# Will this change to a Trainium2 kernel pass its check?

The kernel runs 3 model parts in a row (pythia1b, helium, granmoe) on the 8 cores of one Trainium2 chip. It is written with Tile and Bass and kept as a source tree under src/, which a build step joins into one file. The check builds it, runs it in the instruction-level simulator with the race detector on, and compares the outputs with a reference. The source before the change passes.

## The change

~~~diff
--- a/src/granmoe/attend.py
+++ b/src/granmoe/attend.py
@@ -49,7 +49,7 @@
         k.release(bank, ready)
 def mix(k, bank):
     k.bank(bank)
-    k.hold(k.pe, k.values_made)
+    k.hold(k.pe, *k.values_made)
     out, p = k.a.f32(bank, P, 48), k.a["g_p"]
     for pair in range(PAIRS):
         for lane in range(LANES):
--- a/src/granmoe/prepare.py
+++ b/src/granmoe/prepare.py
@@ -34,13 +34,13 @@
     k.keys_repeated = k.done("pool", k.pool.tensor_copy(k.a["keys_t"][:, :, PAST:], k.a["keys_t"][:, :, : COLUMNS - PAST]))
 def clear_parts(k):
     k.parts_cleared = k.done("dve", k.dve.memset(k.a["recv_z"], 0.0))
-def sort_values(k, lanes):
-    k.hold(k.dve, k.loaded["v_stage"])
-    if LANES - 1 in lanes:
-        k.settle("dve", k.dve.memset(k.a["v_past"][64 : NEW + 1, LANES - 1, :], 0.0))
-    for lane in lanes:
-        source = k.a["v_stage"].rearrange("p b (l e) -> p l b e", l=LANES)[:, lane]
-        k.values_made = k.done("dve", k.dve.tensor_copy(k.a["v_past"][:ROWS, lane].rearrange("p (b e) -> p b e", b=SEQS), source))
+def clear_new_value(k):
+    k.value_cleared = k.settle("dve", k.dve.memset(k.a["v_past"][64 : NEW + 1, LANES - 1, :], 0.0))
+def sort_values(k, engine, lane):
+    on, copy = (k.dve, k.dve.tensor_copy) if engine == "dve" else (k.act, k.act.copy)
+    k.hold(on, k.loaded["v_stage"], k.value_cleared)
+    source = k.a["v_stage"].rearrange("p b (l e) -> p l b e", l=LANES)[:, lane]
+    return k.done(engine, copy(k.a["v_past"][:ROWS, lane].rearrange("p (b e) -> p b e", b=SEQS), source))
 def _turned(k, w, out):
     by_cos, by_sin = (k.a["f_tmp"][:, n, :].rearrange("p (d h e) -> p d h e", d=TILES, h=2) for n in range(2))
     k.hold(k.dve, k.now("dve"))
--- a/src/helium/body.py
+++ b/src/helium/body.py
@@ -3,12 +3,11 @@
 from src.granmoe import prepare
 from src.helium import down, gate_up, norm
 from src.pythia1b import finish
-SORT_AT = {4: (0, 1), 5: (2, 3)}
 def gate_and_up(k):
     k.act.preload_act_table_set("natural_log_exp_and_others")
     k.joined, k.squared = [None] * 7, [None, None]
     k.hold(k.act, arrival(k, "y"), sent(k, "part_b"))
-    k.h_in_ready += [norm.scale_input(k, d) for d in range(4, 16)]
+    k.h_in_ready += [norm.scale_input(k, d) for d in range(len(k.h_in_ready), 16)]
     for half in range(2):
         norm.squares(k, half)
     for f in range(7):
@@ -20,8 +19,7 @@
         gate_up.join(k, f, banks, gated, upped)
         if f == 1:
             k.piece_b = rows_from_tiles(k, "own_b", "piece_b", 6, "dve", k.folded_b)
-        if f in SORT_AT:
-            prepare.sort_values(k, SORT_AT[f])
+            prepare.clear_new_value(k)
     k.gate_up_done = k.now("pe")
 def down_first(k):
     prepare.clear_parts(k)
--- a/src/pythia1b/second.py
+++ b/src/pythia1b/second.py
@@ -14,11 +14,12 @@
         mlp.gelu(k, f, 0, f % 4, mlp.up(k, f, 0, f % 4))
     k.up_done = k.now("pe")
 def down_first_half(k):
+    k.h_in_ready = []
     for d in range(16):
         bank = d % 4
-        if d == 14:
+        if d in (13, 15):
             k.hold(k.dve, arrival(k, "y"))
-            k.h_in_ready = [norm.scale_input(k, n) for n in range(4)]
+            k.h_in_ready += [norm.scale_input(k, len(k.h_in_ready)) for _ in range(5)]
         mlp.keep_part(k, d, "send_a", bank, mlp.down(k, d, 0, bank))
     k.parts_a = (k.now("act"), k.now("dve"))
     k.down_a_done = k.now("pe")
--- a/src/schedule.py
+++ b/src/schedule.py
@@ -38,9 +38,9 @@
     projections = load.projections(k)
     k.stream.feed(projections[:1], k.loaded["x0"])
     k.stream.feed(projections[1:2], k.loaded["x1"])
-    k.stream.feed(projections[2:] + load.up(k))
+    k.stream.feed(projections[2:])
     vectors.load_rest(k)
-    k.stream.feed(load.out(k) + g_load.projections(k) + g_load.past(k, "k_past", "k_past"))
+    k.stream.feed(load.up(k) + load.out(k) + g_load.projections(k) + g_load.past(k, "k_past", "k_past"))
     prompt.front(k)
     prompt.projections(k)
     up = h_load.up_low(k) + h_load.up_high(k)
@@ -52,11 +52,12 @@
     exchange.scatter_parts(k, "part_b", "send_b", "recv_b", *k.parts_b)
     second.turn_keys(k)
     exchange.signal(k, "turned", k.keys_read)
+    k.stream.feed(up[1:2], arrival(k, "part_b"), exchange.sent(k, "part_b"))
     prepare.repeat_keys(k)
     k.folded_b = finish.fold(k, 1, "b", 4)
     exchange.gather(k, "y", exchange.flat(k.a["own_b"]), k.a["recv_y"], k.folded_b, arrival(k, "turned"))
     second.up_first_half(k)
-    k.stream.feed(up[1:] + h_load.down(k), arrival(k, "y"), exchange.sent(k, "y"), k.up_done)
+    k.stream.feed(up[2:] + h_load.down(k), arrival(k, "y"), exchange.sent(k, "y"), k.up_done)
     second.down_first_half(k)
     k.stream.feed(g_load.past(k, "v_past", "v_stage") + g_load.output(k), k.down_a_done)
     exchange.scatter_parts(k, "part_a", "send_a", "recv_a", *k.parts_a)
@@ -68,7 +69,9 @@
     exchange.gather(k, "x", k.a["send_x"], k.a["recv_x"], k.shared, k.parts_cleared)
     h_body.down_lane(k, 0)
     exchange.scatter_lane(k, "part_h0", "send_h", 0, "recv_h0", *k.parts_h, arrival(k, "gated"))
+    k.values_made = [prepare.sort_values(k, engine, lane) for engine, lane in (("dve", 0), ("dve", 1), ("act", 2))]
     h_body.down_lane(k, 1)
+    k.values_made.append(prepare.sort_values(k, "act", 3))
     exchange.scatter_lane(k, "part_h1", "send_h", 1, "recv_h1", *k.parts_h)
     k.piece_a = rows_from_tiles(k, "own_a", "piece_a", 3, "act", k.folded_a)
     exchange.to_root(k, [exchange.rows_job(k, "rows_a", "piece_a", "rows_a", k.piece_a)])
~~~

## Review

The change moves stream feeds, splits the value sort between dve and act, and scales the norm input at other points. What order does src/schedule.py give to feeds and exchanges around the changed lines?

~~~text
$ cat -n src/schedule.py | sed -n '1,80p'
1	from src.common import consts, exchange, store, vectors
2	from src.common.exchange import arrival
3	from src.common.fold import rows_from_tiles
4	from src.granmoe import body as g_body
5	from src.granmoe import finish as g_finish
6	from src.granmoe import load as g_load
7	from src.granmoe import prepare, project
8	from src.helium import body as h_body
9	from src.helium import load as h_load
10	from src.pythia1b import finish, load, prompt, second
11	def run(k):
12	    with k.open("constants", ends=("pool",)):
13	        consts.emit(k)
14	        prepare.constants(k)
15	    with k.open("stack") as section:
16	        layer_one(k)
17	        layer_two(k)
18	        layer_three(k)
19	        section.finish("w_o w_down", k.down_a_done)
20	        section.finish("x w_v w_q w_k h_a h_m", k.up_done)
21	        section.finish("w_gate", k.gate_up_done)
22	        store.rows_landed(k, section, "rows_b", "rows_b")
23	        section.finish("rows_a", k.piece_a)
24	    store.prompt_rows(k, 1, "rows_b")
25	    with k.open("rows") as section:
26	        store.rows_landed(k, section, "rows_a", "rows_a")
27	    store.prompt_rows(k, 0, "rows_a")
28	    with k.open("final"):
29	        g_finish.fold(k, 1)
30	        exchange.all_sent(k)
31	    store.decoded(k)
32	    with k.open("last") as section:
33	        store.rows_landed(k, section, "rows_h", "rows_h")
34	    store.helium_rows(k)
35	def layer_one(k):
36	    vectors.load_gains(k)
37	    k.stream.feed(load.prompt(k))
38	    projections = load.projections(k)
39	    k.stream.feed(projections[:1], k.loaded["x0"])
40	    k.stream.feed(projections[1:2], k.loaded["x1"])
41	    k.stream.feed(projections[2:] + load.up(k))
42	    vectors.load_rest(k)
43	    k.stream.feed(load.out(k) + g_load.projections(k) + g_load.past(k, "k_past", "k_past"))
44	    prompt.front(k)
45	    prompt.projections(k)
46	    up = h_load.up_low(k) + h_load.up_high(k)
47	    k.stream.feed(h_load.gate(k) + up[:1], k.k_filled)
48	    prompt.attention_and_up(k)
49	    k.hold(k.pool, k.softmax_done)
50	    project.clear(k)
51	    prompt.down_second_half(k)
52	    exchange.scatter_parts(k, "part_b", "send_b", "recv_b", *k.parts_b)
53	    second.turn_keys(k)
54	    exchange.signal(k, "turned", k.keys_read)
55	    prepare.repeat_keys(k)
56	    k.folded_b = finish.fold(k, 1, "b", 4)
57	    exchange.gather(k, "y", exchange.flat(k.a["own_b"]), k.a["recv_y"], k.folded_b, arrival(k, "turned"))
58	    second.up_first_half(k)
59	    k.stream.feed(up[1:] + h_load.down(k), arrival(k, "y"), exchange.sent(k, "y"), k.up_done)
60	    second.down_first_half(k)
61	    k.stream.feed(g_load.past(k, "v_past", "v_stage") + g_load.output(k), k.down_a_done)
62	    exchange.scatter_parts(k, "part_a", "send_a", "recv_a", *k.parts_a)
63	def layer_two(k):
64	    h_body.gate_and_up(k)
65	    exchange.to_root(k, [exchange.rows_job(k, "rows_b", "piece_b", "rows_b", k.piece_b, arrival(k, "part_a"))])
66	    exchange.signal(k, "gated", k.gate_up_done)
67	    h_body.down_first(k)
68	    exchange.gather(k, "x", k.a["send_x"], k.a["recv_x"], k.shared, k.parts_cleared)
69	    h_body.down_lane(k, 0)
70	    exchange.scatter_lane(k, "part_h0", "send_h", 0, "recv_h0", *k.parts_h, arrival(k, "gated"))
71	    h_body.down_lane(k, 1)
72	    exchange.scatter_lane(k, "part_h1", "send_h", 1, "recv_h1", *k.parts_h)
73	    k.piece_a = rows_from_tiles(k, "own_a", "piece_a", 3, "act", k.folded_a)
74	    exchange.to_root(k, [exchange.rows_job(k, "rows_a", "piece_a", "rows_a", k.piece_a)])
75	def layer_three(k):
76	    g_body.decode(k)
77	    z = ("z", [(lambda rank: k.a["recv_z"][:, rank, :], k.a["g_part"])], (k.part_z,))
78	    exchange.to_root(k, [z, exchange.rows_job(k, "rows_h", "piece_h", "rows_h", k.piece_h)])
~~~

Lines 35-74 of src/schedule.py give the old order: up[1:] and the helium down weights wait for y, its sends and k.up_done; the change sends up[1:2] early behind part_b and its sends. Which files make up the whole of src/, so that the memory layout and the other readers of the changed tiles can be opened by name?

~~~text
$ wc -l src/*
    1 src/NAME
  206 src/build.py
   64 src/common/arena.py
   30 src/common/consts.py
   62 src/common/exchange.py
   19 src/common/fold.py
   35 src/common/kit.py
   16 src/common/norms.py
   71 src/common/order.py
   12 src/common/shapes.py
   14 src/common/store.py
   20 src/common/stream.py
   47 src/common/vectors.py
   77 src/granmoe/attend.py
   19 src/granmoe/body.py
   14 src/granmoe/config.py
   22 src/granmoe/finish.py
   14 src/granmoe/load.py
   37 src/granmoe/plan.py
   65 src/granmoe/prepare.py
   53 src/granmoe/project.py
   38 src/helium/body.py
    5 src/helium/config.py
   23 src/helium/down.py
   12 src/helium/finish.py
   32 src/helium/gate_up.py
   18 src/helium/load.py
   24 src/helium/norm.py
   23 src/helium/plan.py
   24 src/main.py
   50 src/pythia1b/attend.py
    8 src/pythia1b/config.py
   30 src/pythia1b/finish.py
   19 src/pythia1b/load.py
   42 src/pythia1b/mlp.py
   27 src/pythia1b/norm.py
   50 src/pythia1b/plan.py
   39 src/pythia1b/project.py
   75 src/pythia1b/prompt.py
   27 src/pythia1b/rope.py
   24 src/pythia1b/second.py
   27 src/pythia1b/spread.py
   78 src/schedule.py
 1593 total
~~~

The list showed the files of src/. It did not show the memory placements, which lie likely in the plan.py files. What exactly do hold, done, settle and bank do in src/common/kit.py?

~~~text
$ cat -n src/common/kit.py | sed -n '1,35p'
1	from concourse import mybir
2	from src.common.order import ENGINES, Bank, Count, Section, hold
3	from src.common.stream import Stream
4	ALU = mybir.AluOpType
5	ACT = mybir.ActivationFunctionType
6	class Kit:
7	    def __init__(self, tc, arena, ins, outs):
8	        self.tc, self.nc, self.a, self.ins, self.outs = tc, tc.nc, arena, ins, outs
9	        self.pe, self.act, self.dve = tc.nc.tensor, tc.nc.scalar, tc.nc.vector
10	        self.pool, self.sp = tc.nc.gpsimd, tc.nc.sync
11	        self.counts = {name: Count(self, "count_" + name) for name in ENGINES}
12	        self.banks = [Bank(b) for b in range(8)]
13	        self.section, self.seen = None, {}
14	        self.stream = Stream(self)
15	        self.small = {name: Count(self, "small_" + name, step=16) for name in ("gains", "rest")}
16	        self.loaded, self.ports = {}, {}
17	    def all_counts(self):
18	        return [*self.counts.values(), *self.stream.slots, *self.small.values()]
19	    def open(self, name, ends=("pe", "act", "dve")):
20	        return Section(self, name, ends)
21	    def hold(self, engine, *marks):
22	        hold(self, engine, marks)
23	    def done(self, engine, inst):
24	        return self.counts[engine].mark(inst)
25	    def settle(self, engine, inst):
26	        mark = self.done(engine, inst)
27	        self.hold(getattr(self, engine), mark)
28	        return mark
29	    def now(self, engine):
30	        return self.counts[engine].now()
31	    def bank(self, number):
32	        self.hold(self.pe, *self.banks[number].free)
33	        self.banks[number].free = ()
34	    def release(self, number, *marks):
35	        self.banks[number].free += marks
~~~

Lines 25-28 of kit.py show settle holding the same engine. Whether two live tiles share bytes is decided by the plans. Where does src/pythia1b/plan.py put the weights of the first layer, and until which phase?

~~~text
$ cat -n src/pythia1b/plan.py | sed -n '1,50p'
1	from src.common.arena import BF16, F32
2	from src.common.shapes import HALF, OWN, P, T, TILES
3	BUFFERS = [
4	    ("x", "w1", 0, (P, 3, 2048), BF16, "front", "front"),
5	    ("w_v", "w1", 12288, (P, 2, 2048), BF16, "front", "qk"),
6	    ("w_q", "w1", 20480, (P, 2, 2048), BF16, "front", "qk"),
7	    ("w_k", "w1", 28672, (P, 2, 2048), BF16, "front", "qk"),
8	    ("h_a", "w1", 36864, (P, TILES, T), BF16, "front", "qk"),
9	    ("h_m", "w1", 49152, (P, TILES, T), BF16, "front", "up"),
10	    ("w_up", "w2", 0, (P, 2, 8192), BF16, "front", "up"),
11	    ("w_o", "w3", 0, (P, 2, 2048), BF16, "front", "down_a"),
12	    ("w_down", "w3", 8192, (P, 8, 2048), BF16, "front", "down_a"),
13	    ("hid", "act", 0, (P, 8, T), BF16, "attend", "down_a"),
14	    ("q_t", "act", 6144, (P, 2, T), BF16, "qk", "attend"),
15	    ("k_t", "act", 7680, (P, 2, T), BF16, "qk", "attend"),
16	    ("junk", "act", 12288, (P, 2048), BF16, "front", "front"),
17	    ("v_r", "act", 13824, (P, 3, OWN), BF16, "qk", "attend"),
18	    ("probs", "act", 11520, (P, 3, T), BF16, "attend", "attend"),
19	    ("probs_t", "act", 9216, (P, 3, T), BF16, "attend", "attend"),
20	    ("mix_t", "act", 15360, (P, 2, T), BF16, "attend", "down_a"),
21	    ("rope_tab", "act", 16896, (64, 2, T), BF16, "front", "attend"),
22	    ("rope_tmp", "act", 18432, (64, 2, T), F32, "qk", "attend"),
23	    ("send_b", "act", 21504, (P, TILES, HALF), BF16, "down_b", "fold"),
24	    ("recv_b", "act", 27648, (P, 8, 2 * HALF), BF16, "down_b", "fold"),
25	    ("send_a", "act", 6144, (P, TILES, HALF), BF16, "down_a", "gate_up"),
26	    ("recv_a", "act", 33792, (P, 8, 2 * HALF), BF16, "down_b", "gate_up"),
27	    ("own_b", "act", 12288, (P, 2, HALF), BF16, "fold", "hdown"),
28	    ("own_a", "act", 13440, (P, 2, HALF), BF16, "fold", "gate_up"),
29	    ("fold_tmp", "act", 20480, (P, HALF), F32, "fold", "gate_up"),
30	    ("recv_y", "act", 39936, (P, 8, 2 * HALF), BF16, "down_b", "decode"),
31	    ("piece_b", "act", 16896, (96, 2, OWN), BF16, "fold", "gate_up"),
32	    ("piece_a", "act", 17920, (96, 2, OWN), BF16, "fold", "gate_up"),
33	    ("x_own", "act", 66176, (96, 4, OWN), BF16, "front", "gate_up"),
34	    ("rows_b", "w3", 0, (96, 2, 2048), BF16, "fold", "gate_up"),
35	    ("rows_a", "w3", 8192, (96, 2, 2048), BF16, "fold", "gate_up"),
36	    ("gains", "const", 0, (P, 88), F32, "front", "final"),
37	    ("rows_ln", "const", 4096, (8, 1024), BF16, "front", "front"),
38	    ("rows_rms", "const", 6144, (12, OWN), BF16, "front", "front"),
39	    ("bias_raw", "const", 864, (P, 20), BF16, "front", "final"),
40	    ("bias", "const", 928, (P, 20), F32, "front", "final"),
41	    ("stats", "const", 1024, (P, 2, 4, 6), F32, "front", "front"),
42	    ("moments", "const", 1312, (P, 2, 2), F32, "front", "front"),
43	    ("norm_scale", "const", 1344, (P, 3), F32, "front", "front"),
44	    ("act_sums", "const", 1376, (P, 4), F32, "front", "front"),
45	    ("row_max", "const", 1408, (P, 3, 2), F32, "front", "attend"),
46	    ("row_sum", "const", 1440, (P, 3, 2), F32, "front", "attend"),
47	    ("trig_raw", "const", 1472, (P, 3, 2, 32), BF16, "front", "front"),
48	]
49	GAIN_A, BIAS_A, GAIN_M, BIAS_M, GAIN_H, GAIN_G = 0, 16, 32, 48, 64, 80
50	B_Q, B_K, B_V, B_UP, B_O, B_DOWN, B_OUT = 0, 2, 4, 6, 14, 16, 18
~~~

The value sort writes v_past from v_stage, and the norm input has its own tile. Where does src/granmoe/plan.py place v_stage and v_past, and what shares their bytes?

~~~text
$ cat -n src/granmoe/plan.py | sed -n '1,37p'
1	from src.common.arena import BF16, F32
2	from src.common.shapes import P
3	from src.granmoe.config import COLUMNS, HEAD, LANES, NEW, PADDED, PAIRS, ROWS, SEQS, TILES
4	SMALL = 8192
5	BUFFERS = [
6	    ("k_past", "act", 36864, (ROWS, SEQS, LANES * HEAD), BF16, "front", "up"),
7	    ("v_stage", "w3", 28672, (ROWS, SEQS, LANES * HEAD), BF16, "gate_up", "gate_up"),
8	    ("v_past", "w3", 16384, (NEW + 1, LANES, SEQS * HEAD), BF16, "gate_up", "decode"),
9	    ("g_wq", "act", 49152, (P, TILES, 2 * HEAD), BF16, "front", "attend"),
10	    ("g_wk", "act", 51200, (P, TILES, HEAD), BF16, "front", "attend"),
11	    ("g_wv", "act", 52224, (P, TILES, HEAD), BF16, "front", "attend"),
12	    ("f_tmp", "act", 53248, (P, 2, TILES * HEAD), F32, "front", "attend"),
13	    ("g_wo", "w2", 28672, (P, 2, 1024), BF16, "gate_up", "final"),
14	    ("keys_t", "act", 49152, (P, PAIRS, COLUMNS), BF16, "up", "decode"),
15	    ("f_q", "act", 57984, (P, TILES, 2, 2 * HEAD), BF16, "front", "decode"),
16	    ("f_k", "act", 62080, (P, TILES, 2 * HEAD), BF16, "front", "decode"),
17	    ("f_v", "act", 64128, (P, TILES, 2 * HEAD), BF16, "front", "decode"),
18	    ("recv_z", "w1", 45056, (P, 8, 256), BF16, "hdown", "final"),
19	    ("g_trig", "const", 3264, (P, 2, 32), BF16, "front", "final"),
20	    ("parity", "const", 2816, (P, PAIRS, 2, 2), F32, "front", "final"),
21	    ("pick_new", "const", 3008, (NEW + 1, P), BF16, "front", "final"),
22	    ("g_x", "const", 3392, (P, TILES, PADDED), BF16, "up", "decode"),
23	    ("g_sq", "w1", SMALL + 512, (P, TILES, SEQS), BF16, "hdown", "decode"),
24	    ("g_root", "w1", SMALL + 896, (P, SEQS), F32, "hdown", "decode"),
25	    ("g_mask", "w1", SMALL + 992, (P, PAIRS, 2, 2), F32, "hdown", "decode"),
26	    ("g_q", "w1", SMALL + 1184, (P, PAIRS, 2, 2), BF16, "hdown", "decode"),
27	    ("g_ktmp", "w1", SMALL + 1280, (P, PAIRS, 2), F32, "hdown", "decode"),
28	    ("g_v", "w1", SMALL + 1376, (P, SEQS), F32, "hdown", "decode"),
29	    ("g_top", "w1", SMALL + 1472, (P, 2, 48), F32, "hdown", "decode"),
30	    ("g_diff", "w1", SMALL + 1856, (P, LANES, 48), F32, "hdown", "decode"),
31	    ("g_p", "w1", SMALL + 2624, (P, LANES, 48), BF16, "hdown", "decode"),
32	    ("g_tmp", "w1", SMALL + 3008, (P, 3, 48), F32, "hdown", "decode"),
33	    ("g_mix", "const", 3904, (P, 16, 2, 2), BF16, "up", "decode"),
34	    ("g_part", "w1", SMALL + 3584, (P, 256), BF16, "hdown", "decode"),
35	    ("g_rows", "w1", SMALL + 4096, (P, 256), F32, "hdown", "final"),
36	    ("g_out", "w1", SMALL + 5120, (P, 256), BF16, "hdown", "final"),
37	]
~~~

The plans show v_past and v_stage over w_down. Hazard beside them: the new list in second.py reads len of k.h_in_ready while that list is still unextended. Which tile index does scale_input in src/helium/norm.py take, and on which engine does it write h_in?

~~~text
$ cat -n src/helium/norm.py | sed -n '1,24p'
1	from src.common.kit import ACT, ALU
2	from src.common.norms import inverse_root
3	from src.common.shapes import CORES, HALF, P
4	from src.helium.config import WIDTH
5	from src.pythia1b.plan import GAIN_H
6	def scale_input(k, d):
7	    i, j = divmod(d, 2)
8	    y, gain = k.a["recv_y"][:, i, j * HALF : (j + 1) * HALF], k.a["gains"][:, GAIN_H + d : GAIN_H + d + 1]
9	    return k.done("dve", k.dve.tensor_scalar(k.a["h_in"][:, d, :], y, gain, None, ALU.mult))
10	def squares(k, half):
11	    cores = slice(4 * half, 4 * half + 4)
12	    y = k.a["recv_y"][:, cores, :].rearrange("p r (j t) -> p r j t", j=2)
13	    sq = k.a["h_sq"][:, cores]
14	    k.hold(k.dve, k.done("act", k.act.activation(sq, y, ACT.Square)))
15	    k.squared[half] = k.done("dve", k.dve.tensor_tensor(sq[:, :, 0, :], sq[:, :, 0, :], sq[:, :, 1, :], ALU.add))
16	def root(k, bank):
17	    k.bank(bank)
18	    out = k.a.f32(bank, P, HALF)
19	    for r in range(CORES):
20	        k.hold(k.pe, k.squared[r // 4])
21	        last = k.pe.matmul(out, k.a["ones"], k.a["h_sq"][:, r, 0, :], start=r == 0, stop=r == CORES - 1)
22	    k.hold(k.act, k.done("pe", last))
23	    k.root_ready = inverse_root(k, k.a["h_root"], out, WIDTH, k.a["eps"])
24	    k.release(bank, k.root_ready)
~~~

If some tiles of h_in are left unwritten, a reader must exist to make it fire. Line 21 of kit.py shows that hold takes marks one by one. How do the matmuls of src/helium/gate_up.py read h_in, on which marks do they wait, and which engine runs join, ahead of the moved memset?

~~~text
$ cat -n src/helium/gate_up.py | sed -n '1,32p'
1	from src.common.kit import ACT, ALU
2	from src.common.shapes import HALF, TILES, by_tile
3	from src.helium.config import tile_rows
4	def tile_of(k, name, d):
5	    block = d // 2
6	    if name == "w_gate":
7	        return by_tile(k.a[name])[:, d, :], k.loaded[f"w_gate{block // 2}"]
8	    if block < 5:
9	        return by_tile(k.a["h_up_lo"])[:, d, :], k.loaded[f"h_up_lo{int(block > 1)}"]
10	    return by_tile(k.a["h_up_hi"])[:, d - 10, :], k.loaded["h_up_hi0"]
11	def product(k, name, f, bank):
12	    rows = tile_rows(f)
13	    k.bank(bank)
14	    out = k.a.f32(bank, rows, HALF)
15	    for d in range(TILES):
16	        w, loaded = tile_of(k, name, d)
17	        k.hold(k.pe, k.h_in_ready[d], loaded)
18	        last = k.pe.matmul(out, w[:, 128 * f : 128 * f + rows], k.a["h_in"][:, d, :], start=d == 0, stop=d == TILES - 1)
19	    return k.done("pe", last)
20	def join(k, f, banks, gated, upped):
21	    rows, slot = tile_rows(f), f % 2
22	    tmp, root = k.a[f"h_tmp{slot}"][:rows], k.a["h_root"][:rows]
23	    k.hold(k.dve, gated, k.root_ready, k.joined[f - 2] if f > 1 else None)
24	    scaled = k.done("dve", k.dve.tensor_tensor(tmp[:, 0, :], k.a.f32(banks[0], rows, HALF), root, ALU.mult))
25	    k.release(banks[0], scaled)
26	    k.hold(k.act, scaled)
27	    silu = k.done("act", k.act.activation(tmp[:, 0, :], tmp[:, 0, :], ACT.Silu))
28	    k.hold(k.dve, upped)
29	    scaled = k.done("dve", k.dve.tensor_tensor(tmp[:, 1, :], k.a.f32(banks[1], rows, HALF), root, ALU.mult))
30	    k.release(banks[1], scaled)
31	    k.hold(k.dve, silu, scaled)
32	    k.joined[f] = k.done("dve", k.dve.tensor_tensor(k.a["h_hid"][:rows, f, :], tmp[:, 0, :], tmp[:, 1, :], ALU.mult))
~~~

The changed loop in second.py calls scale_input at two points, with the held engine dve. What do the lines of src/pythia1b/second.py put around them?

~~~text
$ cat -n src/pythia1b/second.py | sed -n '1,24p'
1	from src.common.exchange import arrival
2	from src.granmoe import prepare
3	from src.helium import norm
4	from src.pythia1b import mlp
5	from src.pythia1b.config import HID_TILES
6	KEY_BANKS = (4, 5, 6, 7)
7	def turn_keys(k):
8	    k.hold(k.dve, k.now("dve"))
9	    transposed = [prepare.transpose_keys(k, group, bank) for group, bank in enumerate(KEY_BANKS)]
10	    for group, bank in enumerate(KEY_BANKS):
11	        prepare.keep_keys(k, group, bank, transposed[group])
12	def up_first_half(k):
13	    for f in range(HID_TILES):
14	        mlp.gelu(k, f, 0, f % 4, mlp.up(k, f, 0, f % 4))
15	    k.up_done = k.now("pe")
16	def down_first_half(k):
17	    for d in range(16):
18	        bank = d % 4
19	        if d == 14:
20	            k.hold(k.dve, arrival(k, "y"))
21	            k.h_in_ready = [norm.scale_input(k, n) for n in range(4)]
22	        mlp.keep_part(k, d, "send_a", bank, mlp.down(k, d, 0, bank))
23	    k.parts_a = (k.now("act"), k.now("dve"))
24	    k.down_a_done = k.now("pe")
~~~

The lines of norm.py show that scale_input appends nothing, so line 22 of second.py as changed likely scales tile 0 five times, then tile 5 five times, leaving tiles 1-4 and 6-9 unwritten. A passing source with unwaited same-engine rewrites would show that these are accepted. Which lines of src/ hold an engine on its own latest count or settle an instruction, and which memsets stand unsettled before a rewrite?

~~~text
$ grep -rnE 'settle\(|hold\(k\.(\w+), k\.now\("|memset' src
src/common/kit.py:25:    def settle(self, engine, inst):
src/common/consts.py:20:    k.settle("pool", pool.memset(a["ident"], 0.0))
src/common/consts.py:22:    pool.memset(a["eps_ln"], EPS_LN)
src/common/consts.py:23:    pool.memset(a["eps"], EPS)
src/common/consts.py:24:    pool.memset(a["ones"], 1.0)
src/common/consts.py:25:    k.settle("pool", pool.memset(a["causal"], 0.0))
src/common/consts.py:28:    k.settle("pool", pool.memset(a["turn"], 0.0))
src/common/consts.py:29:    k.settle("pool", diagonal(k, a["turn"], 32, -1.0))
src/common/consts.py:30:    k.settle("pool", diagonal(k, a["turn"], -32, 1.0))
src/common/vectors.py:45:    k.settle("pool", k.pool.tensor_copy(wide[:, :B_OUT], raw[:, :B_OUT]))
src/common/norms.py:7:    k.settle("dve", last)
src/common/norms.py:10:    k.settle("act", k.act.activation(out, total, ACT.Ln, bias=eps, scale=1.0 / width))
src/common/norms.py:13:    k.settle("act", k.act.activation(junk, rows, ACT.Identity, accum_out=sums[:, 0:1]))
src/common/norms.py:14:    k.settle("act", k.act.mul(sums[:, 1:2], sums[:, 0:1], -1.0 / rows.shape[-1]))
src/pythia1b/finish.py:23:    k.hold(k.dve, k.now("dve"))
src/pythia1b/finish.py:24:    k.settle("dve", k.dve.tensor_reduce(tmp, parts, axis=mybir.AxisListType.X, op=ALU.add))
src/pythia1b/attend.py:19:    k.settle("dve", k.dve.tensor_reduce(top[:, 0:1], s, axis=mybir.AxisListType.X, op=ALU.max))
src/pythia1b/attend.py:28:    k.settle("dve", k.dve.reciprocal(total[:, 1:2], total[:, 0:1]))
src/pythia1b/second.py:8:    k.hold(k.dve, k.now("dve"))
src/granmoe/project.py:9:    k.pool.memset(k.a["g_x"], 0.0)
src/granmoe/project.py:10:    k.cleared = k.settle("pool", k.pool.memset(k.a["g_mix"], 0.0))
src/granmoe/project.py:36:    k.settle("dve", k.dve.tensor_tensor(k.a["g_mask"], k.a["parity"], root, ALU.mult))
src/granmoe/project.py:51:    k.settle("dve", k.dve.tensor_tensor(k.a["g_ktmp"], key, mask[:, :, :, 0], ALU.mult))
src/granmoe/prepare.py:9:    k.settle("pool", k.pool.memset(parity, 0.0))
src/granmoe/prepare.py:10:    k.settle("pool", k.pool.memset(parity[0:64, :, 0, :], 1.0))
src/granmoe/prepare.py:11:    k.settle("pool", k.pool.memset(parity[64:128, :, 1, :], 1.0))
src/granmoe/prepare.py:12:    k.settle("pool", k.pool.memset(pick, 0.0))
src/granmoe/prepare.py:13:    k.settle("pool", diagonal(k, pick, NEW, 1.0, step=0))
src/granmoe/prepare.py:36:    k.parts_cleared = k.done("dve", k.dve.memset(k.a["recv_z"], 0.0))
src/granmoe/prepare.py:40:        k.settle("dve", k.dve.memset(k.a["v_past"][64 : NEW + 1, LANES - 1, :], 0.0))
src/granmoe/prepare.py:46:    k.hold(k.dve, k.now("dve"))
src/granmoe/prepare.py:51:    k.hold(k.dve, k.now("dve"))
src/granmoe/prepare.py:54:    k.hold(k.dve, k.now("dve"))
src/granmoe/attend.py:42:    k.settle("dve", k.dve.reciprocal(tmp[:, 0, :], total))
src/granmoe/attend.py:61:    added = k.settle("dve", k.dve.tensor_tensor(tmp[:, 2, :], tmp[:, 1, :], out, ALU.add))
~~~

prepare.py lines 9-11 settle overlapping pool memsets one after another, while line 9 of norm.py settles nothing. Which lines of the programming-model pages say what two accesses of one engine need between them, above all two writes?

~~~text
$ grep -rnE '[Ss]ame.engine|own engine|one engine'"'"'s (own )?(writes|accesses)' docs/trainium-docs/programming-models
(library or docs, not printed)
~~~

The grep pointed to docs/trainium-docs/programming-models/01-bass.md line 203, where same-engine waits are called often required. The write-after-write rule decides whether the repeats of tile 0 count as a race before any read of h_in. Do the lines around 203 include or exempt two writes by one engine?

~~~text
$ cat -n docs/trainium-docs/programming-models/01-bass.md | sed -n '170,249p'
(library or docs, not printed)
~~~

The lines around 203 of 01-bass.md call same-engine waits often required and do not settle write after write, so that rule stays open. Weighing it against line 40 of prepare.py, which settles a Vector memset before a Vector copy of the same tile, which outcome does the check give for the repeated scaling of tiles 0 and 5?

## Verdict

1. The change loads up[1:2] early, sorts values on dve and act, clears v_past sooner, and scales h_in at d 13 and 15.
2. v_past lies over w_down. The memset waited for v_stage, loaded after k.down_a_done. Now join at f 1 stands ahead on dve, holding a pe mark made after the down matmuls: likely closed. Both sort engines hold v_stage and value_cleared, and mix holds the four marks.
3. Scaling still holds y on dve (second.py line 20). The comprehension reads len(k.h_in_ready) before += extends the list, and scale_input (norm.py lines 6-9) appends nothing. Tile 0 is therefore scaled five times at d 13, tile 5 five times at d 15. body.py adds tiles 10-15. Tiles 1-4 and 6-9 stay unwritten.
4. The five writes of h_in tile 0 are consecutive dve instructions with no wait between; previously each tile was written once. The source settles such rewrites (prepare.py line 40). Whether the detector exempts write after write on one engine was not found, so this is open, weighed as likely reported.
5. If exempt, gate_up.py line 18 reads unwritten tile 1: a bad read. The rewrite comes earlier in the run, so a data race weighs most.

Forecast: data race.

## The check

~~~text
tile_stack_pythia1b_helium_granmoe.py: 41 modules, 1431 lines
E   concourse.bass_interp.WorkerRaceCondition: Worker process crashed during simulation: 4 (exit code 1), 5 (exit code 1)
E   Worker 4 raised bass_rust.RaceCondition: Single-core race (core 3)
E   WRITE(timed_kernel/h_in_1617) without proper synchronization with prior op WRITE(timed_kernel/h_in_1617) which is DVE instruction #95, but this WRITE is only synchronized with DVE instructions through #92.
E   Prior Instruction I-1618 : DVE TensorScalarPtr wait:S[arrived_y]>=16 out=[dt.bfloat16@timed_kernel/h_in_1617_set:[[3072, 128], [1, 192]]] in=[dt.bfloat16@timed_kernel/recv_y_1282_set:[[3072, 128], [1, 192]], dt.float32@timed_kernel/gains_319_set+64:[[88, 128], [1, 1]]] op0=AluOpType.mult reverse0=False op1=AluOpType.bypass reverse1=False apply_transpose=False is_tensor_scalar_addr=False is_scalar_tensor_tensor=False is_tensor_tensor_scan=False negate_second_output=False  update:S[count_dve]++1 layer=timed_kernel
E   Current Instruction I-1619 : DVE TensorScalarPtr out=[dt.bfloat16@timed_kernel/h_in_1617_set:[[3072, 128], [1, 192]]] in=[dt.bfloat16@timed_kernel/recv_y_1282_set:[[3072, 128], [1, 192]], dt.float32@timed_kernel/gains_319_set+64:[[88, 128], [1, 1]]] op0=AluOpType.mult reverse0=False op1=AluOpType.bypass reverse1=False apply_transpose=False is_tensor_scalar_addr=False is_scalar_tensor_tensor=False is_tensor_tensor_scan=False negate_second_output=False  update:S[count_dve]++1 layer=timed_kernel
E   Prior WRITE AP: PhysicalAccessPattern(ap=[[3072, 128], [1, 192]], offset=0, dtype=dt.bfloat16, dynamic_ap_info=None, memref='timed_kernel/h_in_1617', memsetref='timed_kernel/h_in_1617_set', shape_register=None, bass_ap=None)
E   Current WRITE AP: PhysicalAccessPattern(ap=[[3072, 128], [1, 192]], offset=0, dtype=dt.bfloat16, dynamic_ap_info=None, memref='timed_kernel/h_in_1617', memsetref='timed_kernel/h_in_1617_set', shape_register=None, bass_ap=None)
E   Shadow view of prior WRITE:1172
E   Shadow view of current WRITE:1172
E   Prior Instruction Traceback:
E     File "test_sim_stack_pythia1b_helium_granmoe.py", line 1161, in test_tile_stack_pythia1b_helium_granmoe
E       _rtest()
E     File "test_sim_stack_pythia1b_helium_granmoe.py", line 867, in test_tile_stack_pythia1b_helium_granmoe
E       _ret = tile_stack_pythia1b_helium_granmoe_kernel(tc, ins, outs)
E     File "src/main.py:24, in tile_stack_pythia1b_helium_granmoe_kernel
E       schedule__run(k)
E     File "src/schedule.py:16, in schedule__run
E       schedule__layer_one(k)
E     File "src/schedule.py:61, in schedule__layer_one
E       pythia1b_second__down_first_half(k)
E     File "src/pythia1b/second.py:22, in pythia1b_second__down_first_half
E       k.h_in_ready += [helium_norm__scale_input(k, len(k.h_in_ready)) for _ in range(5)]
E     File "src/helium/norm.py:9, in helium_norm__scale_input
E       return k.done("dve", k.dve.tensor_scalar(k.a["h_in"][:, d, :], y, gain, None, common_kit__ALU.mult))
E   Current Instruction Traceback:
E     File "test_sim_stack_pythia1b_helium_granmoe.py", line 1161, in test_tile_stack_pythia1b_helium_granmoe
E       _rtest()
E     File "test_sim_stack_pythia1b_helium_granmoe.py", line 867, in test_tile_stack_pythia1b_helium_granmoe
E       _ret = tile_stack_pythia1b_helium_granmoe_kernel(tc, ins, outs)
E     File "src/main.py:24, in tile_stack_pythia1b_helium_granmoe_kernel
E       schedule__run(k)
E     File "src/schedule.py:16, in schedule__run
E       schedule__layer_one(k)
E     File "src/schedule.py:61, in schedule__layer_one
E       pythia1b_second__down_first_half(k)
E     File "src/pythia1b/second.py:22, in pythia1b_second__down_first_half
E       k.h_in_ready += [helium_norm__scale_input(k, len(k.h_in_ready)) for _ in range(5)]
E     File "src/helium/norm.py:9, in helium_norm__scale_input
E       return k.done("dve", k.dve.tensor_scalar(k.a["h_in"][:, d, :], y, gain, None, common_kit__ALU.mult))
E   caused by RuntimeError: in instruction I-1619: OpDebugInfo(OpDebugInfoData { op_name: None, tensorizer_id: None, filename: Some("tile_stack_pythia1b_helium_granmoe.py"), lineno: Some(1114), bass_funcname: Some("helium_norm__scale_input"), kernel_name: Some("test_tile_stack_pythia1b_helium_granmoe:timed_kernel"), 
E   (The other workers' errors are in this exception's `raised`, and on stderr.)
1 failed
~~~

## Finding the cause

The run answered the open question: the detector reports two Vector writes to h_in, I-1618 and I-1619, the second with no wait on the first, both from line 22 of src/pythia1b/second.py. What do the lines of that file read exactly now, so that a patch can give each tile its own index?

~~~text
$ cat -n src/pythia1b/second.py | sed -n '1,25p'
1	from src.common.exchange import arrival
2	from src.granmoe import prepare
3	from src.helium import norm
4	from src.pythia1b import mlp
5	from src.pythia1b.config import HID_TILES
6	KEY_BANKS = (4, 5, 6, 7)
7	def turn_keys(k):
8	    k.hold(k.dve, k.now("dve"))
9	    transposed = [prepare.transpose_keys(k, group, bank) for group, bank in enumerate(KEY_BANKS)]
10	    for group, bank in enumerate(KEY_BANKS):
11	        prepare.keep_keys(k, group, bank, transposed[group])
12	def up_first_half(k):
13	    for f in range(HID_TILES):
14	        mlp.gelu(k, f, 0, f % 4, mlp.up(k, f, 0, f % 4))
15	    k.up_done = k.now("pe")
16	def down_first_half(k):
17	    k.h_in_ready = []
18	    for d in range(16):
19	        bank = d % 4
20	        if d in (13, 15):
21	            k.hold(k.dve, arrival(k, "y"))
22	            k.h_in_ready += [norm.scale_input(k, len(k.h_in_ready)) for _ in range(5)]
23	        mlp.keep_part(k, d, "send_a", bank, mlp.down(k, d, 0, bank))
24	    k.parts_a = (k.now("act"), k.now("dve"))
25	    k.down_a_done = k.now("pe")
~~~

Open are the readers of w_k and h_a, now that h_up_lo1 is loaded behind part_b over their bytes. Where in the whole of src/ are w_k and h_a read or written?

~~~text
$ grep -rnE '"w_k"|"h_a"|w_\{|"w_" \+|"h_"|recv_b|"h_up_lo"|h_\{' src
src/schedule.py:52:    exchange.scatter_parts(k, "part_b", "send_b", "recv_b", *k.parts_b)
src/pythia1b/spread.py:22:        k.h_a_ready[d] = k.done("dve", k.dve.tensor_scalar(k.a["h_a"][:, d, :], out[:, d % 2, :], gain, bias, ALU.mult, ALU.add))
src/pythia1b/project.py:15:        k.v_last = k.pe.matmul(out, k.a["h_a"][:, d, n * P : (n + 1) * P], w[:, d, :], start=d == 0 and n != 1, stop=d == TILES - 1, skip_group_check=True)
src/pythia1b/project.py:22:        last = k.pe.matmul(k.a.f32(bank + e, P, T), w[:, d, e * P : (e + 1) * P], k.a["h_a"][:, d, :], start=d == 0, stop=d == TILES - 1)
src/pythia1b/plan.py:7:    ("w_k", "w1", 28672, (P, 2, 2048), BF16, "front", "qk"),
src/pythia1b/plan.py:8:    ("h_a", "w1", 36864, (P, TILES, T), BF16, "front", "qk"),
src/pythia1b/plan.py:24:    ("recv_b", "act", 27648, (P, 8, 2 * HALF), BF16, "down_b", "fold"),
src/pythia1b/prompt.py:32:            last = project.channels(k, "w_k", d, project.K_BANK)
src/pythia1b/load.py:9:        for name in ("w_v", "w_q", "w_k"):
src/granmoe/load.py:8:    for name, to in (("w_q", "g_wq"), ("w_k", "g_wk"), ("w_v", "g_wv")):
src/helium/plan.py:6:    ("h_up_lo", "w1", 28160, (P, 5, 2 * HIDDEN), BF16, "attend", "gate_up"),
src/helium/load.py:12:    return _blocks(k, "w_up", "h_up_lo", 0, 2, 3)
src/helium/gate_up.py:9:        return by_tile(k.a["h_up_lo"])[:, d, :], k.loaded[f"h_up_lo{int(block > 1)}"]
~~~

The lines show the cause: line 22 of second.py reads the list length while the list is unextended. For the early load of h_up_lo1, the grep shows h_a and w_k read in project.py and prompt.py line 32, lines of the projections likely done before part_b is sent. Does the check pass once each of the ten scalings takes its own tile?

The message names I-1618 and I-1619, two Vector writes through h_in at offset 0, the second with no wait on the first. Both come from scale_input, called at line 22 of src/pythia1b/second.py. That line, set by the change, evaluates the whole comprehension before += extends k.h_in_ready. scale_input returns a mark and appends nothing, so len(k.h_in_ready) stays 0 for five calls at d 13 and would stay 5 for five calls at d 15. Tile 0 is therefore written five times in a row, with no wait on the earlier write. Tiles 1-4 and 6-9 would never be written here, and line 10 of src/helium/body.py as changed goes on from tile 10. Line 21 of the source before the change used distinct indices 0 to 3.

~~~diff
--- a/src/pythia1b/second.py
+++ b/src/pythia1b/second.py
@@ -19,7 +19,8 @@
         bank = d % 4
         if d in (13, 15):
             k.hold(k.dve, arrival(k, "y"))
-            k.h_in_ready += [norm.scale_input(k, len(k.h_in_ready)) for _ in range(5)]
+            first = len(k.h_in_ready)
+            k.h_in_ready += [norm.scale_input(k, first + n) for n in range(5)]
         mlp.keep_part(k, d, "send_a", bank, mlp.down(k, d, 0, bank))
     k.parts_a = (k.now("act"), k.now("dve"))
     k.down_a_done = k.now("pe")
~~~

The ten scalings now write tiles 0-4 at d 13 and 5-9 at d 15, and body.py writes 10-15, so each h_in tile is written once and its mark sits at its own index. The reported race should disappear and the check likely passes, since no other hazard of the change was found to fire.

~~~text
tile_stack_pythia1b_helium_granmoe.py: 41 modules, 1432 lines
Relative error of output 0 in the simulator: 4.123e-03
Relative error of output 1 in the simulator: 4.886e-03
Relative error of output 2 in the simulator: 4.886e-03
1 passed
~~~

## Why

The changed line 22 of src/pythia1b/second.py computed the tile index as len(k.h_in_ready) inside a comprehension, and += extended that list only after the whole comprehension was evaluated. scale_input in src/helium/norm.py returns a mark and appends nothing, so the index stayed 0 for the five calls at d 13, and dve was given tile 0 of h_in repeatedly with no wait in between. The first run reported a RaceCondition between the writes I-1618 and I-1619, both traced to that line. With the length stored in first and the index first + n, the check passed with the rest of the change in place. In these runs, repeated dve writes to one h_in tile with no wait between them failed, while scaling each of the sixteen tiles once, its mark stored at its own index, held.

Read before the verdict: src/schedule.py:1-80, src/common/kit.py:1-35, src/pythia1b/plan.py:1-50, src/granmoe/plan.py:1-37, src/helium/norm.py:1-24, src/helium/gate_up.py:1-32, src/pythia1b/second.py:1-24, docs/trainium-docs/programming-models/01-bass.md:170-249.
